# Will this change to a Trainium2 kernel pass its check?

The kernel runs 3 model parts in a row (gpt2xl, stablelm, starcoder3) on the 8 cores of one Trainium2 chip. It is written with Tile and Bass and kept as a source tree under src/, which a build step joins into one file. The check builds it, runs it in the instruction-level simulator with the race detector on, and compares the outputs with a reference. The source before the change passes.

## The change

~~~diff
--- a/src/common/arena.py
+++ b/src/common/arena.py
@@ -11,17 +11,27 @@
 def meet(a, b):
     early, late = sorted((a, b), key=lambda i: (i.traced, i.first))
     return early.last >= late.first
-def place(items):
-    offsets, done = {}, []
-    for it in sorted(items, key=lambda i: (-(i.last - i.first + 1) * i.nbytes, i.name)):
+def first_fit(items):
+    offsets, done, height = {}, [], 0
+    for it in items:
         at = 0
         for other in sorted((o for o in done if meet(o, it)), key=lambda o: offsets[o.name]):
             if at + it.nbytes <= offsets[other.name]:
                 break
             at = max(at, offsets[other.name] + other.nbytes)
-        assert at + it.nbytes <= LIMIT, f"no room for {it.name}: {at} + {it.nbytes}"
         offsets[it.name] = at
+        height = max(height, at + it.nbytes)
         done.append(it)
+    return height, offsets
+def place(items):
+    tries = []
+    for weight in (0, 1, 2, 4, 8, 16, 64):
+        order = sorted(items, key=lambda i: (-(i.last - i.first + weight) * i.nbytes, i.name))
+        tries.append(first_fit(order))
+        order = sorted(items, key=lambda i: (-(i.last - i.first + 1) // (weight + 1), -i.nbytes, i.name))
+        tries.append(first_fit(order))
+    height, offsets = min(tries, key=lambda t: t[0])
+    assert height <= LIMIT, f"the plan needs {height} bytes a partition"
     return offsets
 class Arena:
     def __init__(self, tc, stack, items):
--- a/src/gpt2xl/attend.py
+++ b/src/gpt2xl/attend.py
@@ -6,11 +6,10 @@
     pieces = range(0, n, WIDE)
     high = k.arena.tile("high", [PARTS, 4, 2], F32)
     for h in range(4):
-        rows = heads.rows(h)
         for piece, a in enumerate(pieces):
             b = min(a + WIDE, n)
             ps = k.arena.acc()
-            nc.tensor.matmul(ps[:, : b - a], heads.q[h][rows, at], heads.k[h][rows, a:b], start=True, stop=b < n)
+            nc.tensor.matmul(ps[:, : b - a], heads.q[h][:, at], heads.k[h][:, a:b], start=True, stop=b < n)
             if b == n:
                 nc.tensor.matmul(ps[:, b - a - PARTS : b - a], c.ident[:], c.mask_qk[:], start=False, stop=True)
             nc.vector.tensor_reduce(high[:, h, piece : piece + 1], ps[:, : b - a], axis=ROW, op=ALU.max)
--- a/src/gpt2xl/finish.py
+++ b/src/gpt2xl/finish.py
@@ -6,12 +6,13 @@
         self.k, self.chunk, self.own = k, chunk, own
         self.total = k.arena.tile(chunk.name("total"), [PARTS, chunk.width], BF16)
         self.y = k.arena.tile(chunk.name("y0"), [PARTS, chunk.width], BF16)
-    def reduce(self, part):
+    def pull(self, part):
         turns = self.chunk.turns
         pull(self.k, [
             reduce(self.total[t::turns], part[:, t, :], "R (S p) (g c) -> S (g p) c", g=self.chunk.groups)
             for t in range(turns)
         ])
+    def add(self):
         self.k.nc.vector.tensor_add(self.y[:], self.total[:], self.own.x1[:])
     def store(self):
         k, chunk = self.k, self.chunk
--- a/src/gpt2xl/plan.py
+++ b/src/gpt2xl/plan.py
@@ -42,17 +42,16 @@
     out += [Item(f"w_up{b}", 4 * UP, BF16, "qkv0", "up1") for b in range(3)]
     out += [Item(f"w_down{i}", 2 * D, BF16, "qkv1", "down1", traced="qkv0") for i in range(3)]
     return out + [Item(f"{n}{h}", T, BF16, "ln1", "att1") for n in "qk" for h in range(4)]
-LIVES = (("qkv1", "proj0", "up0", "down0", "up1"), ("att1", "proj1", "up1", "down1", "out3"))
-def of_chunk(c, att, proj, up, down, end):
+LIVES = (("qkv1", "proj0", "att1", "up0", "down0", "up1"), ("att1", "proj1", "down0", "up1", "down1", "out3"))
+def of_chunk(c, att, proj, norm, up, down, end):
     n = c.n
-    after_norm = "up0" if c.index == 0 else "up1"
     rows = [
-        ("avg", PARTS, F32, "ln1", proj), ("x_own", c.width, BF16, "ln1", proj), ("x1", c.width, F32, proj, end),
+        ("avg", PARTS, F32, "ln1", norm), ("x_own", c.width, BF16, "ln1", proj), ("x1", c.width, F32, proj, end),
         ("hT", KT * c.tokens, BF16, "ln1", "qkv0" if c.index == 0 else "qkv1"),
         ("send_pair", CORES * n, BF16, att, proj), ("send_rest", CORES * n, BF16, att, proj),
         ("mix_pair", CORES * n, BF16, att, proj), ("mix_third", (CORES + 1) * n, BF16, att, proj),
-        ("mix_shared", n, BF16, "ln1", proj), ("h2_own", MAIN_KT * n, BF16, proj, after_norm),
-        ("h2_own_tail", 4 * n, BF16, proj, after_norm), ("h2", CORES * MAIN_KT * n, BF16, proj, up),
+        ("mix_shared", n, BF16, "ln1", proj), ("h2_own", MAIN_KT * n, BF16, norm, up),
+        ("h2_own_tail", 4 * n, BF16, norm, up), ("h2", CORES * MAIN_KT * n, BF16, norm, up),
         ("h2_tail", CORES * n, BF16, "ln1", up), ("hidden", len(UP_TILES) * c.tokens, BF16, up, down),
         ("part", c.turns * D, BF16, down, end), ("total", c.width, BF16, down, end), ("y0", c.width, BF16, down, end),
     ]
--- a/src/schedule.py
+++ b/src/schedule.py
@@ -80,9 +80,11 @@
         )
         with scope("att0"):
             first = chain(attend.all_maxima(k, FIRST, heads), attend.Mix(k, FIRST, heads, self.swap[0].sources()).run())
-            drain(weave(chain(take(values, 2), norm.flip(rows, self.hT[1], 256)), take(first, 3)))
-            drain(weave(chain(keys, values), first, (1, 2)))
+            drain(weave(norm.flip(rows, self.hT[1], 256), take(first, 3)))
+            drain(weave(keys, first, (1, 3)))
             self.swap[0].run()
+        with scope("max1"):
+            drain(weave(values, attend.all_maxima(k, SECOND, heads), (1, 3)))
     def second_chunk(self):
         k, scope, heads = self.k, self.k.nc.named_scope, self.heads
         own = self.own
@@ -93,17 +95,23 @@
             drain(project(k, FIRST, self.wo, self.swap[0], own[0]))
         self.w2 = load2.Weights(k)
         k.stream.issue(*self.w2.in_loads(), *self.w2.down_loads())
-        attention = chain(attend.all_maxima(k, SECOND, heads), attend.Mix(k, SECOND, heads, self.swap[1].sources()).run())
+        attention = attend.Mix(k, SECOND, heads, self.swap[1].sources()).run()
         with scope("att1"):
-            drain(take(attention, 1))
+            drain(take(attention, 2))
             rows = self.norm2[0].rows(own[0].x1)
-            drain(take(attention, 2))
+            drain(take(attention, 8))
             self.norm2[0].flip(rows, self.small.groups)
             self.norm2[0].share()
             drain(attention)
-            self.swap[1].run()
+            wait = self.swap[1].run()
         self.finish = [Finish(k, c, o) for c, o in zip(CHUNKS, own)]
         self.mlp = [mlp.Mlp(k, c, self.w, n, self.small.later) for c, n in zip(CHUNKS, self.norm2)]
+        self.w3, self.cache = load3.Weights(k), Cache(k)
+        first, *rest = self.w3.in_loads()
+        k.stream.issue(first, after=wait)
+        k.stream.issue(*rest)
+        for pair in range(2):
+            self.cache.load_keys(pair)
         with scope("up0"):
             self.mlp[0].prepare()
             drain(self.mlp[0].up())
@@ -124,28 +132,25 @@
         with scope("up1"):
             self.mlp[1].prepare()
             up = self.mlp[1].up()
-            self.finish[0].reduce(self.mlp[0].part)
+            self.finish[0].pull(self.mlp[0].part)
+            self.finish[0].add()
             drain(take(up, 3))
             rows = self.stable.rows(self.finish[0].y)
             drain(take(up, 1))
             self.stable.flip(rows, self.small)
-            wait = self.stable.share()
-            self.w3 = load3.Weights(k)
-            self.cache = Cache(k)
-            first, *rest = self.w3.in_loads()
-            k.stream.issue(first, after=wait)
-            k.stream.issue(*rest)
-            self.raw = [self.cache.load_keys(pair) for pair in range(6)]
-            k.stream.issue(self.cache.value_load(), *self.w3.o_loads())
+            self.stable.share()
+            drain(take(up, 1))
+            drain(self.cache.turn_and_load((0, 1)))
             self.finish[0].store()
             drain(up)
         with scope("gate2"):
             self.w2.pad()
-            drain(self.mlp2.gate_up())
+            drain(weave(self.mlp2.gate_up(), self.cache.turn_and_load((2, 3)), (2, 2)))
+            k.stream.issue(self.cache.value_load(), *self.w3.o_loads())
         self.finish[0].write(k.nc.scalar)
         self.finish2.residual(self.finish[0].every)
         with scope("down2"):
-            drain(self.mlp2.down())
+            drain(weave(self.mlp2.down(), self.cache.turn_and_load((4, 5)), (2, 1)))
     def last(self):
         k, scope = self.k, self.k.nc.named_scope
         with scope("down1"):
@@ -164,18 +169,21 @@
             own = qkv3.project(k, self.w3, self.norm3.h, self.small.rows3)
             new = qkv3.NewRows(k, own)
             drain(down)
-            self.finish[1].reduce(self.mlp[1].part)
-            self.finish[1].store()
-        with scope("cache3"):
-            for pair in range(6):
-                drain(self.cache.flip(pair, self.raw[pair]))
         with scope("turn3"):
             qkv3.turn(k, new, self.small.rows3, self.pad, self.cache.keys)
+            self.finish[1].pull(self.mlp[1].part)
         with scope("att3"):
-            own = attend3.run(k, self.pad, self.cache, new)
-        self.finish[1].write(k.nc.scalar)
+            attend = attend3.Attend(k, self.pad, self.cache, new)
+            steps = attend.run()
+            drain(take(steps, 1))
+            self.finish[1].add()
+            self.finish[1].store()
+            drain(steps)
         with scope("out3"):
-            out3.run(k, own, self.w3, self.small.rows3, x)
+            every, wait = out3.share(k, attend.own)
+            y = out3.project(k, every, self.w3, self.small.rows3, x)
+            self.finish[1].write(k.nc.sync)
+            out3.store(k, y)
 def run(k):
     p = Program(k)
     x = p.start()
--- a/src/starcoder3/attend.py
+++ b/src/starcoder3/attend.py
@@ -54,21 +54,24 @@
     out = k.arena.tile("mix3", [PARTS, PARTS], BF16)
     nc.vector.tensor_scalar_mul(out[rows, :], ps[rows, 0:PARTS], reciprocal)
     return out
-def run(k, pad, cache, new):
-    nc = k.nc
-    own = k.arena.tile("mix3_own", [PARTS, HEADS, SEQS], BF16)
-    for first in range(0, PAIRS, BATCH):
-        pairs = range(first, min(first + BATCH, PAIRS))
-        count = len(pairs) * SLOT
-        rows = slice(0, count)
-        tiles = scores(k, pairs, pad, cache.keys)
-        p, reciprocal = softmax(k, rows, tiles)
-        pt = flip(k, count, p)
-        m = mix(k, pairs, pt, cache, new, reciprocal, rows)
-        ps = k.arena.flip()
-        nc.tensor.transpose(ps[:, 0:count], m[rows, :], k.consts.ident[0:count, 0:count])
-        for j, pair in enumerate(pairs):
-            b, g = pair // KV, pair % KV
-            nc.vector.tensor_copy(own[:, g * GROUP : (g + 1) * GROUP, b], ps[:, j * SLOT : j * SLOT + GROUP])
-    return own
+class Attend:
+    def __init__(self, k, pad, cache, new):
+        self.k, self.pad, self.cache, self.new = k, pad, cache, new
+        self.own = k.arena.tile("mix3_own", [PARTS, HEADS, SEQS], BF16)
+    def run(self):
+        k, nc = self.k, self.k.nc
+        for first in range(0, PAIRS, BATCH):
+            pairs = range(first, min(first + BATCH, PAIRS))
+            count = len(pairs) * SLOT
+            rows = slice(0, count)
+            tiles = scores(k, pairs, self.pad, self.cache.keys)
+            p, reciprocal = softmax(k, rows, tiles)
+            pt = flip(k, count, p)
+            m = mix(k, pairs, pt, self.cache, self.new, reciprocal, rows)
+            ps = k.arena.flip()
+            nc.tensor.transpose(ps[:, 0:count], m[rows, :], k.consts.ident[0:count, 0:count])
+            for j, pair in enumerate(pairs):
+                b, g = pair // KV, pair % KV
+                nc.vector.tensor_copy(self.own[:, g * GROUP : (g + 1) * GROUP, b], ps[:, j * SLOT : j * SLOT + GROUP])
+            yield
 
--- a/src/starcoder3/cache.py
+++ b/src/starcoder3/cache.py
@@ -4,19 +4,18 @@
 PER_BANK = 8
 class Cache:
     def __init__(self, k):
-        self.k = k
+        self.k, self.raw = k, {}
         self.keys = k.arena.tile("k_t", [PARTS, PAIRS, PAST + 4], BF16)
         self.values = k.arena.tile("v3", [PARTS, PAIRS, TILES, PARTS], BF16)
     def _source(self, name, pair):
         return self.k.ins["starcoder3_" + name][pair // KV, pair % KV].rearrange("(p t) e -> p t e", t=TILES)
-    def load_keys(self, pair):
-        raw = self.k.arena.tile("k_raw", [PARTS, TILES, PARTS], BF16)
-        self.k.stream.issue(Load([raw], [(raw[:], self._source("k_past", pair))]))
-        return raw
+    def load_keys(self, pair, after=None):
+        self.raw[pair] = raw = self.k.arena.tile("k_raw", [PARTS, TILES, PARTS], BF16)
+        self.k.stream.issue(Load([raw], [(raw[:], self._source("k_past", pair))]), after=after)
     def value_load(self):
         return Load([self.values], [(self.values[:, pair], self._source("v_past", pair)) for pair in range(PAIRS)])
-    def flip(self, pair, raw):
-        k, nc = self.k, self.k.nc
+    def flip(self, pair):
+        k, nc, raw = self.k, self.k.nc, self.raw[pair]
         for a in range(0, TILES, PER_BANK):
             n = min(PER_BANK, TILES - a)
             ps = k.arena.flip()
@@ -25,4 +24,9 @@
             copy = nc.vector.tensor_copy if a else nc.scalar.copy
             copy(self.keys[:, pair, a * PARTS : (a + n) * PARTS], ps[:, 0 : n * PARTS])
             yield
+    def turn_and_load(self, pairs):
+        for pair in pairs:
+            yield from self.flip(pair)
+            if pair + 2 < PAIRS:
+                self.load_keys(pair + 2)
 
--- a/src/starcoder3/out.py
+++ b/src/starcoder3/out.py
@@ -11,10 +11,12 @@
     x = k.arena.tile("x3", [B, QC], BF16)
     nc.scalar.dma_start(x[:], wide[:, ds(k.rank * QC, QC)])
     return x
-def run(k, own, w, small, x):
+def share(k, own):
+    every = k.arena.tile("mix3_every", [PARTS, CORES, HEADS, SEQS], BF16)
+    wait = exchange(k, [gather(every[:].rearrange("p r h b -> p r (h b)"), own[:].rearrange("p h b -> p (h b)"), "R p f -> S p R f")])
+    return every, wait
+def project(k, every, w, small, x):
     nc = k.nc
-    every = k.arena.tile("mix3_every", [PARTS, CORES, HEADS, SEQS], BF16)
-    exchange(k, [gather(every[:].rearrange("p r h b -> p r (h b)"), own[:].rearrange("p h b -> p (h b)"), "R p f -> S p R f")])
     mix = k.arena.tile("mix3_t", [PARTS, HEADS, B], BF16)
     nc.vector.tensor_copy(mix[:].rearrange("p h (r b) -> p r h b", r=CORES), every[:])
     ps = k.arena.acc()
@@ -24,7 +26,9 @@
     nc.tensor.matmul(ps[0:B, 0:QC], small.ones[:], small.row(QC + 2 * KC, QC), start=False, stop=True)
     y = k.arena.tile("y2_own", [B, QC], BF16)
     nc.vector.tensor_tensor(y[:], ps[0:B, 0:QC], x[:], ALU.add)
+    return y
+def store(k, y):
     out = k.arena.tile("y2", [B, CORES, QC], BF16)
     exchange(k, [gather(out[:], y[:], "R p c -> S p R c")])
-    nc.sync.dma_start(k.outs[2][:, :].rearrange("s (r c) -> s r c", r=CORES), out[:])
+    k.nc.sync.dma_start(k.outs[2][:, :].rearrange("s (r c) -> s r c", r=CORES), out[:])
 
--- a/src/starcoder3/plan.py
+++ b/src/starcoder3/plan.py
@@ -9,13 +9,13 @@
         Item("cos_sin", 2, BF16, "ln1", "qkv3"),
         Item("turn_m", PARTS, BF16, "ln1", "qkv3"),
         Item("turn_s", PARTS, BF16, "ln1", "qkv3"),
-        *[Item(f"w_q3_{i}", KT // 2 * QC, BF16, "gate2", "qkv3", traced="up1") for i in range(2)],
-        Item("w_k3", KT * KC, BF16, "gate2", "qkv3", traced="up1"),
-        Item("w_v3", KT * KC, BF16, "gate2", "qkv3", traced="up1"),
-        *[Item(f"w_o3_{i}", HEADS // 2 * QC, BF16, "down2", "out3", traced="up1") for i in range(2)],
-        Item("k_raw", TILES * PARTS, BF16, "down2", "att3", bufs=PAIRS, traced="up1"),
-        Item("k_t", PAIRS * (PAST + 4), BF16, "qkv3", "att3"),
-        Item("v3", PAIRS * TILES * PARTS, BF16, "gate2", "att3", traced="up1"),
+        *[Item(f"w_q3_{i}", KT // 2 * QC, BF16, "down0", "qkv3", traced="up0") for i in range(2)],
+        Item("w_k3", KT * KC, BF16, "down0", "qkv3", traced="up0"),
+        Item("w_v3", KT * KC, BF16, "down0", "qkv3", traced="up0"),
+        *[Item(f"w_o3_{i}", HEADS // 2 * QC, BF16, "down2", "out3", traced="gate2") for i in range(2)],
+        Item("k_raw", TILES * PARTS, BF16, "down0", "down2", bufs=2, traced="up0"),
+        Item("k_t", PAIRS * (PAST + 4), BF16, "up1", "att3"),
+        Item("v3", PAIRS * TILES * PARTS, BF16, "gate2", "att3"),
         Item("n3_rows", PREV // 4, BF16, "down1", "down1"),
         Item("n3_temp", 16 * ODD, F32, "down1", "down1"),
         Item("h3_own", KT * ODD, BF16, "down1", "qkv3"),
~~~

## Review

The diff replaces place in src/common/arena.py, whose key used last - first + 1, by orders with weight 0 to 64, and it moves many lifetimes in two plans. This look, taken from that hunk, asks how Item, meet, LIMIT and Arena.tile turn a planned lifetime into an address.

~~~text
$ cat -n src/common/arena.py | sed -n '1,75p'
1	from src.common.types import BANK, BF16, F32, PARTS, size_of
2	from src.phases import INDEX
3	LIMIT = 207 * 1024
4	class Item:
5	    def __init__(self, name, elements, dtype, first, last, bufs=1, traced=None):
6	        self.name, self.bufs = name, bufs
7	        self.traced = INDEX[traced or first]
8	        self.each = (elements * size_of(dtype) + 31) // 32 * 32
9	        self.nbytes = self.each * bufs
10	        self.first, self.last = INDEX[first], INDEX[last]
11	def meet(a, b):
12	    early, late = sorted((a, b), key=lambda i: (i.traced, i.first))
13	    return early.last >= late.first
14	def place(items):
15	    offsets, done = {}, []
16	    for it in sorted(items, key=lambda i: (-(i.last - i.first + 1) * i.nbytes, i.name)):
17	        at = 0
18	        for other in sorted((o for o in done if meet(o, it)), key=lambda o: offsets[o.name]):
19	            if at + it.nbytes <= offsets[other.name]:
20	                break
21	            at = max(at, offsets[other.name] + other.nbytes)
22	        assert at + it.nbytes <= LIMIT, f"no room for {it.name}: {at} + {it.nbytes}"
23	        offsets[it.name] = at
24	        done.append(it)
25	    return offsets
26	class Arena:
27	    def __init__(self, tc, stack, items):
28	        self.items = {i.name: i for i in items}
29	        assert len(self.items) == len(items)
30	        self.offsets = place(items)
31	        self.pool = stack.enter_context(tc.sbuf_pool(name="arena", bufs=1))
32	        self.psum = stack.enter_context(tc.psum_pool(name="psum", bufs=2))
33	    def tile(self, name, shape, dtype):
34	        item, elements = self.items[name], 1
35	        for d in shape[1:]:
36	            elements *= d
37	        used = (elements * size_of(dtype) + 31) // 32 * 32
38	        assert used == item.each or (used < item.each and item.bufs == 1), (name, shape)
39	        return self.pool.tile(list(shape), dtype, name=name, tag=name, bufs=item.bufs, offset=self.offsets[name])
40	    def acc(self):
41	        return self.psum.tile([PARTS, BANK // 4], F32, name="acc", tag="acc", bufs=6)
42	    def flip(self, dtype=BF16):
43	        return self.psum.tile([PARTS, BANK // size_of(dtype)], dtype, name="flip" + str(size_of(dtype)), tag="flip", bufs=2)
~~~

src/common/arena.py lines 11 to 13 and 33 to 39 show that two items may share bytes when the item traced first ends before the other begins, with ties broken by first, and that the offset is fixed per name. This look, from the first plan hunk, asks which phases src/gpt2xl/plan.py gives to the tiles around up0, att1 and down0.

~~~text
$ cat -n src/gpt2xl/plan.py | sed -n '1,75p'
1	from src.common.arena import Item
2	from src.common.types import BF16, CORES, F32, PARTS, WIDE
3	from src.gpt2xl.config import CHUNKS, COL, D, HD, KT, MAIN_KT, T, UP, UP_TILES
4	def shared():
5	    out = [
6	        Item("ident", PARTS, BF16, "ln1", "end"),
7	        Item("mask_qk", PARTS, BF16, "ln1", "att1"),
8	        Item("mask_kq", PARTS, BF16, "ln1", "att1"),
9	        Item("eps", 1, F32, "ln1", "qkv1"),
10	        Item("vec_first_rows", PARTS, BF16, "ln1", "ln1"),
11	        Item("vec_first", 30, F32, "ln1", "qkv1"),
12	        Item("same32", PARTS, F32, "ln1", "qkv1"),
13	        Item("same64", PARTS, F32, "ln1", "qkv1"),
14	        Item("b_v", 4 * HD, BF16, "ln1", "qkv1"),
15	        Item("x", D, BF16, "ln1", "qkv1", bufs=3),
16	        Item("ln1_n", D, BF16, "ln1", "qkv1", bufs=3),
17	        Item("ln1_bn", 24, F32, "ln1", "qkv1", bufs=2),
18	        Item("ln1_mv", 4, F32, "ln1", "qkv1", bufs=2),
19	        Item("ln1_rstd", 2, F32, "ln1", "qkv1", bufs=2),
20	        Item("w_q", KT * 4 * HD, BF16, "ln1", "qkv1"),
21	        Item("w_k", KT * 4 * HD, BF16, "ln1", "qkv1"),
22	        Item("w_v", KT * 4 * HD, BF16, "ln1", "qkv1"),
23	        Item("wo_pair0", 4 * D, BF16, "ln1", "proj1"),
24	        Item("wo_pair1", 4 * D, BF16, "ln1", "proj1"),
25	        Item("wo_third", CORES // 2 * D, BF16, "ln1", "proj1"),
26	        Item("wo_shared", D, BF16, "ln1", "proj1"),
27	        Item("w_up_tail", UP, BF16, "qkv0", "up1"),
28	        Item("w_down_last", D, BF16, "qkv0", "down1"),
29	        Item("v_ones", T // PARTS * 4 * PARTS, BF16, "ln1", "att1"),
30	        Item("high", 8, F32, "qkv1", "att1", bufs=2),
31	        Item("low", 32, BF16, "qkv1", "att1", bufs=2),
32	        Item("prob", WIDE, BF16, "qkv1", "att1", bufs=4),
33	        Item("rec", WIDE, F32, "qkv1", "att1", bufs=2),
34	        Item("ln2_m", 2, F32, "proj0", "down0", bufs=2),
35	        Item("ln2_bn", 12, F32, "proj0", "down0", bufs=2),
36	        Item("ln2", 4, F32, "proj0", "down0", bufs=2),
37	        Item("ln2_newton", 4, F32, "proj0", "down0", bufs=2),
38	        Item("ln2_rows", 2 * COL, BF16, "proj0", "down0"),
39	        Item("ln2_temp", MAIN_KT * 32, F32, "proj0", "down0"),
40	        Item("ln2_tail_temp", PARTS, F32, "proj0", "down0"),
41	    ]
42	    out += [Item(f"w_up{b}", 4 * UP, BF16, "qkv0", "up1") for b in range(3)]
43	    out += [Item(f"w_down{i}", 2 * D, BF16, "qkv1", "down1", traced="qkv0") for i in range(3)]
44	    return out + [Item(f"{n}{h}", T, BF16, "ln1", "att1") for n in "qk" for h in range(4)]
45	LIVES = (("qkv1", "proj0", "up0", "down0", "up1"), ("att1", "proj1", "up1", "down1", "out3"))
46	def of_chunk(c, att, proj, up, down, end):
47	    n = c.n
48	    after_norm = "up0" if c.index == 0 else "up1"
49	    rows = [
50	        ("avg", PARTS, F32, "ln1", proj), ("x_own", c.width, BF16, "ln1", proj), ("x1", c.width, F32, proj, end),
51	        ("hT", KT * c.tokens, BF16, "ln1", "qkv0" if c.index == 0 else "qkv1"),
52	        ("send_pair", CORES * n, BF16, att, proj), ("send_rest", CORES * n, BF16, att, proj),
53	        ("mix_pair", CORES * n, BF16, att, proj), ("mix_third", (CORES + 1) * n, BF16, att, proj),
54	        ("mix_shared", n, BF16, "ln1", proj), ("h2_own", MAIN_KT * n, BF16, proj, after_norm),
55	        ("h2_own_tail", 4 * n, BF16, proj, after_norm), ("h2", CORES * MAIN_KT * n, BF16, proj, up),
56	        ("h2_tail", CORES * n, BF16, "ln1", up), ("hidden", len(UP_TILES) * c.tokens, BF16, up, down),
57	        ("part", c.turns * D, BF16, down, end), ("total", c.width, BF16, down, end), ("y0", c.width, BF16, down, end),
58	    ]
59	    return [Item(c.name(name), *rest) for name, *rest in rows]
60	def items():
61	    return shared() + [item for c, lives in zip(CHUNKS, LIVES) for item in of_chunk(c, *lives)]
~~~

Line 2 of src/common/arena.py imports INDEX from src/phases.py, and Arena takes its Item entries as an argument, so the lifetimes are set elsewhere. This look, from line 2 and line 5, asks what the phase order is and which Item rows outside the gpt2xl plan, over the whole of src/, name which phases.

~~~text
$ grep -rnE 'Item\(|INDEX|PHASES|place\(|Arena\(' src
src/starcoder3/plan.py:6:        Item("avg3", PARTS, F32, "ln1", "down1"),
src/starcoder3/plan.py:7:        Item("bias_rows", 2 * QC + 2 * KC, BF16, "ln1", "out3"),
src/starcoder3/plan.py:8:        Item("ones_row", B, BF16, "ln1", "out3"),
src/starcoder3/plan.py:9:        Item("cos_sin", 2, BF16, "ln1", "qkv3"),
src/starcoder3/plan.py:10:        Item("turn_m", PARTS, BF16, "ln1", "qkv3"),
src/starcoder3/plan.py:11:        Item("turn_s", PARTS, BF16, "ln1", "qkv3"),
src/starcoder3/plan.py:12:        *[Item(f"w_q3_{i}", KT // 2 * QC, BF16, "gate2", "qkv3", traced="up1") for i in range(2)],
src/starcoder3/plan.py:13:        Item("w_k3", KT * KC, BF16, "gate2", "qkv3", traced="up1"),
src/starcoder3/plan.py:14:        Item("w_v3", KT * KC, BF16, "gate2", "qkv3", traced="up1"),
src/starcoder3/plan.py:15:        *[Item(f"w_o3_{i}", HEADS // 2 * QC, BF16, "down2", "out3", traced="up1") for i in range(2)],
src/starcoder3/plan.py:16:        Item("k_raw", TILES * PARTS, BF16, "down2", "att3", bufs=PAIRS, traced="up1"),
src/starcoder3/plan.py:17:        Item("k_t", PAIRS * (PAST + 4), BF16, "qkv3", "att3"),
src/starcoder3/plan.py:18:        Item("v3", PAIRS * TILES * PARTS, BF16, "gate2", "att3", traced="up1"),
src/starcoder3/plan.py:19:        Item("n3_rows", PREV // 4, BF16, "down1", "down1"),
src/starcoder3/plan.py:20:        Item("n3_temp", 16 * ODD, F32, "down1", "down1"),
src/starcoder3/plan.py:21:        Item("h3_own", KT * ODD, BF16, "down1", "qkv3"),
src/starcoder3/plan.py:22:        Item("h3_every", CORES * KT * ODD, BF16, "down1", "qkv3"),
src/starcoder3/plan.py:23:        Item("h3", KT * B, BF16, "down1", "qkv3"),
src/starcoder3/plan.py:24:        Item("qkv_own", QC + 2 * KC, BF16, "qkv3", "att3"),
src/starcoder3/plan.py:25:        Item("q_rows", CORES * QC, BF16, "qkv3", "att3"),
src/starcoder3/plan.py:26:        Item("k_rows", CORES * KC, BF16, "qkv3", "att3"),
src/starcoder3/plan.py:27:        Item("v_new", SEQS * CORES * KC, BF16, "qkv3", "att3"),
src/starcoder3/plan.py:28:        Item("q_t", (HEADS + KV) * 4, BF16, "qkv3", "att3"),
src/starcoder3/plan.py:29:        Item("q_pad", PAIRS * SLOT, BF16, "ln1", "att3"),
src/starcoder3/plan.py:30:        Item("p3", TILES * PARTS + 4, BF16, "att3", "att3", bufs=2),
src/starcoder3/plan.py:31:        Item("pt3", (TILES + 1) * PARTS, BF16, "att3", "att3", bufs=2),
src/starcoder3/plan.py:32:        Item("high3", 3, F32, "att3", "att3", bufs=2),
src/starcoder3/plan.py:33:        Item("low3", 4, F32, "att3", "att3", bufs=2),
src/starcoder3/plan.py:34:        Item("sums3", 8, F32, "att3", "att3", bufs=2),
src/starcoder3/plan.py:35:        Item("mix3", PARTS, BF16, "att3", "att3", bufs=2),
src/starcoder3/plan.py:36:        Item("mix3_own", HEADS * SEQS, BF16, "att3", "out3"),
src/starcoder3/plan.py:37:        Item("mix3_every", CORES * HEADS * SEQS, BF16, "att3", "out3"),
src/starcoder3/plan.py:38:        Item("mix3_t", HEADS * B, BF16, "out3", "out3"),
src/starcoder3/plan.py:39:        Item("x3", QC, BF16, "down1", "out3"),
src/starcoder3/plan.py:40:        Item("y2_own", QC, BF16, "out3", "end"),
src/starcoder3/plan.py:41:        Item("y2", CORES * QC, BF16, "out3", "end"),
src/starcoder3/plan.py:42:    ] + [Item("n3_" + n, s, F32, "down1", "down1") for n, s in (("bn", 12), ("m", 2), ("stats", 4), ("stats_newton", 4))]
src/common/arena.py:2:from src.phases import INDEX
src/common/arena.py:7:        self.traced = INDEX[traced or first]
src/common/arena.py:10:        self.first, self.last = INDEX[first], INDEX[last]
(114 lines in all)
~~~

src/gpt2xl/plan.py lines 8 to 61 gave phases by name and the list of Item rows gave the starcoder3 rows, but the index of phases and the stablelm rows were beyond the 40 lines shown. From the mlp2 name of the diff, this look asks for the stablelm rows.

~~~text
$ grep -rnE 'Item\(|ORDER|INDEX|"ln1", "qkv0"|^for |"(gate2|down2)"|^P[A-Z]+ =|enumerate' src/stablelm/plan.py
6:        Item("avg2_a", PARTS, F32, "ln1", "up1"),
7:        Item("avg2_b", PARTS, F32, "ln1", "up1"),
8:        Item("x2", COL, BF16, "ln1", "down1"),
9:        Item("n2_rows", PREV_COL, BF16, "up1", "up1"),
10:        Item("n2_temp", 12 * OWN, F32, "up1", "up1"),
11:        Item("h2s_own", MAIN_KT * OWN, BF16, "up1", "gate2"),
12:        Item("h2s_tail", 4 * OWN, BF16, "up1", "gate2"),
13:        Item("h2s_dup16", OWN, BF16, "up1", "gate2"),
14:        Item("h2s_dup48", OWN, BF16, "up1", "gate2"),
15:        Item("h2s", CORES * MAIN_KT * OWN, BF16, "up1", "gate2"),
16:        Item("h2s_mixed", CORES * OWN, BF16, "up1", "gate2"),
17:        Item("w_in2_dup", 3 * 2 * HID, BF16, "up0", "gate2", traced="att1"),
18:        Item("w_in2_mixed", 2 * HID, BF16, "up0", "gate2", traced="att1"),
19:        Item("tanh2", T, F32, "gate2", "gate2", bufs=2),
20:        Item("silu2", T, F32, "gate2", "gate2", bufs=2),
21:        Item("hidden2", (TILES + 1) * TURNS * PARTS, BF16, "up1", "down2"),
22:        Item("part2", TURNS * D, BF16, "down2", "down1"),
23:        Item("total2", COL, BF16, "down2", "down1"),
24:        Item("y1", COL, BF16, "down2", "qkv3"),
26:    out += [Item(f"w_in2_{b}", 4 * 2 * HID, BF16, "att1", "gate2") for b in range(3)]
27:    out += [Item(f"w_down2_{i}", 3 * D, BF16, "up0", "down2", traced="att1") for i in range(2)]
28:    return out + [Item("n2_" + n, s, F32, "up1", "up1") for n, s in (("bn", 12), ("a", 2), ("b", 2), ("stats", 4), ("stats_newton", 4))]
~~~

src/stablelm/plan.py lines 17, 18 and 27 give the second model's weights an early trace phase and a later first phase, just as the starcoder3 hunk does for w_q3, w_k3 and w_v3; the index itself was not shown. This look, from line 2 of src/common/arena.py, asks for the order of the phases.

~~~text
$ cat -n src/phases.py | sed -n '1,40p'
1	ORDER = (
2	    "ln1", "qkv0", "qkv1", "proj0", "att1", "up0", "proj1", "down0", "up1", "gate2", "down2", "down1", "qkv3", "att3",
3	    "out3", "end",
4	)
5	INDEX = {name: i for i, name in enumerate(ORDER)}
~~~

src/phases.py lines 1 to 5 give the order ... proj0, att1, up0, proj1, down0, up1, gate2 and so on, so w_in2_dup (traced att1, first up0) may share bytes with a tile whose last phase is att1. This look, from the src/schedule.py hunks, asks in what order those tiles are traced.

~~~text
$ cat -n src/schedule.py | sed -n '56,135p'
56	        k, scope, heads, att = self.k, self.k.nc.named_scope, self.heads, self.att
57	        with scope("ln1"):
58	            norm = Norm(k, self.small.first)
59	            rows = norm.pair([t[:] for t in x])
60	            x = [load_x(k, t) for t in (2, 3)]
61	            k.stream.issue(att.load("v"))
62	            self.small.first.flip()
63	            drain(norm.flip(rows, self.hT[0], 0))
64	            rows = norm.pair([t[:] for t in x])
65	            x = [load_x(k, t) for t in (4, 5)]
66	            k.stream.issue(*self.wo.loads())
67	            k.stream.issue(*(o.load() for o in self.own), *self.small.later_loads())
68	        with scope("qkv0"):
69	            drain(qkv.project_qk(k, FIRST, att.q, self.hT[0], heads, heads.q, self.small.first, "b_q"))
70	            drain(qkv.project_qk(k, FIRST, att.key, self.hT[0], heads, heads.k, self.small.first, "b_k"))
71	            drain(norm.flip(rows, self.hT[1], 0))
72	            drain(qkv.project_v(k, FIRST, att.v, self.hT[0], heads, self.small.value_bias))
73	            rows = norm.pair([t[:] for t in x])
74	        self.prepare()
75	        k.stream.issue(*self.w.up_loads(), *self.w.down_loads())
76	        values = qkv.project_v(k, SECOND, att.v, self.hT[1], heads, self.small.value_bias)
77	        keys = chain(
78	            qkv.project_qk(k, SECOND, att.q, self.hT[1], heads, heads.q, self.small.first, "b_q"),
79	            qkv.project_qk(k, SECOND, att.key, self.hT[1], heads, heads.k, self.small.first, "b_k"),
80	        )
81	        with scope("att0"):
82	            first = chain(attend.all_maxima(k, FIRST, heads), attend.Mix(k, FIRST, heads, self.swap[0].sources()).run())
83	            drain(weave(chain(take(values, 2), norm.flip(rows, self.hT[1], 256)), take(first, 3)))
84	            drain(weave(chain(keys, values), first, (1, 2)))
85	            self.swap[0].run()
86	    def second_chunk(self):
87	        k, scope, heads = self.k, self.k.nc.named_scope, self.heads
88	        own = self.own
89	        with scope("proj0"):
90	            self.small.flip()
91	            self.w.scale_bias()
92	            self.small.rows3.rotation()
93	            drain(project(k, FIRST, self.wo, self.swap[0], own[0]))
94	        self.w2 = load2.Weights(k)
95	        k.stream.issue(*self.w2.in_loads(), *self.w2.down_loads())
96	        attention = chain(attend.all_maxima(k, SECOND, heads), attend.Mix(k, SECOND, heads, self.swap[1].sources()).run())
97	        with scope("att1"):
98	            drain(take(attention, 1))
99	            rows = self.norm2[0].rows(own[0].x1)
100	            drain(take(attention, 2))
101	            self.norm2[0].flip(rows, self.small.groups)
102	            self.norm2[0].share()
103	            drain(attention)
104	            self.swap[1].run()
105	        self.finish = [Finish(k, c, o) for c, o in zip(CHUNKS, own)]
106	        self.mlp = [mlp.Mlp(k, c, self.w, n, self.small.later) for c, n in zip(CHUNKS, self.norm2)]
107	        with scope("up0"):
108	            self.mlp[0].prepare()
109	            drain(self.mlp[0].up())
110	        with scope("proj1"):
111	            drain(project(k, SECOND, self.wo, self.swap[1], own[1]))
112	        with scope("down0"):
113	            down = self.mlp[0].down()
114	            drain(take(down, 1))
115	            rows = self.norm2[1].rows(own[1].x1)
116	            drain(take(down, 2))
117	            self.norm2[1].flip(rows, self.small.groups)
118	            self.norm2[1].share()
119	            drain(down)
120	    def middle(self):
121	        k, scope = self.k, self.k.nc.named_scope
122	        self.mlp2 = Mlp2(k, self.w2, self.stable)
123	        self.mlp2.prepare()
124	        with scope("up1"):
125	            self.mlp[1].prepare()
126	            up = self.mlp[1].up()
127	            self.finish[0].reduce(self.mlp[0].part)
128	            drain(take(up, 3))
129	            rows = self.stable.rows(self.finish[0].y)
130	            drain(take(up, 1))
131	            self.stable.flip(rows, self.small)
132	            wait = self.stable.share()
133	            self.w3 = load3.Weights(k)
134	            self.cache = Cache(k)
135	            first, *rest = self.w3.in_loads()
~~~

src/schedule.py lines 94 to 103 trace the second model's weights before the scope att1, so attention's tiles there come later in trace. This look, from the attend.py hunk that drops heads.rows(h), asks where these tiles are allocated and what fills the rows outside heads.rows.

~~~text
$ grep -rnE 'rows\(|arena\.tile\("(high|low|prob|rec|v_ones)|memset|heads\.[qkv]|tile\(f"|^def |^class |yield|split|augment|f"\{' src/gpt2xl/attend.py
3:def maxima(k, i, heads):
7:    high = k.arena.tile("high", [PARTS, 4, 2], F32)
9:        rows = heads.rows(h)
13:            nc.tensor.matmul(ps[:, : b - a], heads.q[h][rows, at], heads.k[h][rows, a:b], start=True, stop=b < n)
18:            yield
19:    low = k.arena.tile("low", [PARTS, 32], BF16)
20:    nc.vector.memset(low[:, 4:32], 0.0)
22:    yield
26:        out = heads.q[h][heads.max_rows(h, 32), at]
31:def all_maxima(k, chunk, heads):
33:        yield from maxima(k, i, heads)
34:class Mix:
44:        nc.tensor.matmul(ps[:, :n], heads.k[h][:, j * PARTS : (j + 1) * PARTS], heads.q[h][:, q0 : chunk.end], start=True, stop=not diagonal)
47:        p = k.arena.tile("prob", [PARTS, WIDE], BF16)
51:        self.k.nc.tensor.matmul(out[:, at : self.chunk.tokens], self.heads.v[:, j, h, :], p[:, :n], start=j == 0, stop=j == self.last)
54:        rec = k.arena.tile("rec", [HD, WIDE], F32)
68:            yield
~~~

src/gpt2xl/attend.py lines 13, 20, 26 and 44 show maxima written into heads.max_rows later and prob and rec allocated inside Mix at lines 47 and 54. This look, from line 9 and the diff's issue, exchange and pull, asks who sets the other rows of heads.q and heads.k and where the stream and exchanges stand.

~~~text
$ grep -rnE 'max_rows\(|def rows\(self, h|class Heads|self\.[qk]\[|(self\.[qk]|[qk]|t|tile)\[.*memset|memset\(.*(q|k|h)\[|class Stream|def issue|def (exchange|pull|gather|reduce)|after|class Stream|def release|wait_ge|sem_|semaphore|\.then_inc|tile_critical|min_val|f"q|add_dep|priority' src
src/starcoder3/qkv.py:26:            scatter(self.q[:], qkv[:, 0:QC], rows),
src/schedule.py:136:            k.stream.issue(first, after=wait)
src/common/stream.py:5:class Stream:
src/common/stream.py:9:        self.ring = [k.tc.alloc_semaphore(f"stream{i}") for i in range(self.RING)]
src/common/stream.py:11:    def issue(self, *loads, queue=None, after=None):
src/common/stream.py:16:            with self.k.tc.tile_critical(name=f"stream{self.count}", done=done) as section:
src/common/stream.py:18:                    (queue or self.k.nc.sync).dma_start(dst, src).then_inc(sem, 16)
src/common/stream.py:19:            if after is not None:
src/common/stream.py:20:                hold(self.k, section, after, "bulk loads keep off an exchange")
src/common/stream.py:21:                after = None
src/common/exchange.py:9:    def issue(self, cc, sem, local=None):
src/common/exchange.py:14:def gather(out, src, pattern, **sizes):
src/common/exchange.py:18:def reduce(out, src, pattern, **sizes):
src/common/exchange.py:20:def exchange(k, moves, name="exchange"):
src/common/exchange.py:26:def pull(k, moves):
src/common/exchange.py:31:        mine = cc.wait_inc(done, k.nc.gpsimd.remote_dma_broadcast_local_sem_inc * len(moves), acquire=outs, block_collective=True)
src/gpt2xl/plan.py:48:    after_norm = "up0" if c.index == 0 else "up1"
src/gpt2xl/plan.py:54:        ("mix_shared", n, BF16, "ln1", proj), ("h2_own", MAIN_KT * n, BF16, proj, after_norm),
src/gpt2xl/plan.py:55:        ("h2_own_tail", 4 * n, BF16, proj, after_norm), ("h2", CORES * MAIN_KT * n, BF16, proj, up),
src/gpt2xl/finish.py:9:    def reduce(self, part):
src/gpt2xl/attend.py:26:        out = heads.q[h][heads.max_rows(h, 32), at]
src/gpt2xl/qkv.py:3:class Heads:
src/gpt2xl/qkv.py:6:        self.q = [tile(f"q{h}", [PARTS, T], BF16) for h in range(4)]
src/gpt2xl/qkv.py:11:            other = self.max_rows(h, HD)
src/gpt2xl/qkv.py:12:            nc.gpsimd.memset(self.q[h][other, :], 0.0)
src/gpt2xl/qkv.py:13:            nc.gpsimd.memset(self.k[h][other, :], 0.0)
src/gpt2xl/qkv.py:14:            nc.gpsimd.tensor_copy(self.k[h][self.max_rows(h, 32), :], k.consts.ident[0:32, h : h + 1].to_broadcast([32, T]))
src/gpt2xl/qkv.py:15:    def rows(self, h):
src/gpt2xl/qkv.py:17:    def max_rows(self, h, count):
src/stablelm/finish.py:21:    def reduce(self, part):
~~~

src/gpt2xl/qkv.py lines 11 to 14 clear the other rows of q over the tile and give k a finite pattern, so the extra contraction rows add zero until line 26 of attend.py writes the maxima. This look, from lines 9 to 21 of src/common/stream.py, asks how loads, ring semaphores and after are ordered.

~~~text
$ cat -n src/common/stream.py | sed -n '1,40p'
1	from src.common.order import hold
2	class Load:
3	    def __init__(self, tiles, pairs):
4	        self.tiles, self.pairs = tiles, pairs
5	class Stream:
6	    RING = 12
7	    def __init__(self, k):
8	        self.k = k
9	        self.ring = [k.tc.alloc_semaphore(f"stream{i}") for i in range(self.RING)]
10	        self.count = 0
11	    def issue(self, *loads, queue=None, after=None):
12	        for load in loads:
13	            sem = self.ring[self.count % self.RING]
14	            self.count += 1
15	            done = {(sem, 16 * len(load.pairs)): [t[:] for t in load.tiles]}
16	            with self.k.tc.tile_critical(name=f"stream{self.count}", done=done) as section:
17	                for dst, src in load.pairs:
18	                    (queue or self.k.nc.sync).dma_start(dst, src).then_inc(sem, 16)
19	            if after is not None:
20	                hold(self.k, section, after, "bulk loads keep off an exchange")
21	                after = None
~~~

src/common/stream.py lines 6 to 18 put loads on nc.sync, unless another queue is given, with a ring of 12 semaphores, and lines 19 to 21 apply after when it is not None. Since the placement hunk picks a new layout, this look asks for the constants that set the byte sizes of the Item rows over the whole of src/.

~~~text
$ grep -rnE '^[A-Z][A-Z_0-9, ]* = |^ +self\.(n|width|tokens|turns|groups|index) = |CHUNKS = |Chunk\(' src
src/starcoder3/config.py:2:B, D, PREV = 24, 3072, 2048
src/starcoder3/config.py:3:PAST = 1408
src/starcoder3/config.py:4:HD, KV, GROUP = 128, 2, 12
src/starcoder3/config.py:5:HEADS = KV * GROUP
src/starcoder3/config.py:6:EPS = 1e-05
src/starcoder3/config.py:7:SCALE = 0.088388348
src/starcoder3/config.py:8:KT = D // PARTS
src/starcoder3/config.py:9:OWN = 24
src/starcoder3/config.py:10:ODD = OWN // 2
src/starcoder3/config.py:11:SEQS = B // CORES
src/starcoder3/config.py:12:PAIRS = SEQS * KV
src/starcoder3/config.py:13:QC = D // CORES
src/starcoder3/config.py:14:KC = KV * HD // CORES
src/starcoder3/config.py:15:TILES = PAST // PARTS
src/starcoder3/config.py:16:SLOT = 32
src/starcoder3/config.py:17:COL = PREV // 4
src/starcoder3/config.py:18:BLOCKS = COL // PARTS
src/starcoder3/config.py:21:SHARDS = {
src/starcoder3/cache.py:4:PER_BANK = 8
src/starcoder3/attend.py:3:KEYS = PAST + 1
src/starcoder3/attend.py:4:BATCH = 4
src/starcoder3/attend.py:5:PIECES = [(a, min(a + WIDE, KEYS)) for a in range(0, KEYS, WIDE)]
src/starcoder3/qkv.py:4:WIDTH = QC + 2 * KC
src/schedule.py:20:FIRST, SECOND = CHUNKS
src/common/arena.py:3:LIMIT = 207 * 1024
src/common/order.py:2:SYNC = mybir.DependencyInfo(mybir.DependencyClass.Sync, mybir.DependencyReason.DATA)
src/common/exchange.py:2:GROUPS = [list(range(CORES))]
src/common/types.py:2:BF16 = mybir.dt.bfloat16
src/common/types.py:3:F32 = mybir.dt.float32
src/common/types.py:4:I32 = mybir.dt.int32
src/common/types.py:5:ALU = mybir.AluOpType
src/common/types.py:6:ACT = mybir.ActivationFunctionType
src/common/types.py:7:ROW = mybir.AxisListType.X
src/common/types.py:9:CORES = 8
src/common/types.py:10:PARTS = 128
src/common/types.py:11:BANK = 2048
src/common/types.py:12:WIDE = 512
src/common/types.py:13:ALL = ("core_a", "core_b", "hbm")
src/common/types.py:14:NEG = -float(2**30)
src/common/norms.py:2:MAGIC = 0x5F3759DF
(91 lines in all)
~~~

The constants gave PAST, TILES, PAIRS and QC, while those of the gpt2xl and stablelm files fell beyond the lines shown. Since prob is rewritten in att1 after the w_in2_dup load is traced, this look, from offset= on line 39 of src/common/arena.py, asks what Tile does when tiles at fixed offsets overlap.

~~~text
$ grep -rnE 'fixed offset|overlap.*(tile|slot|tag|release)|(tile|slot|tag|release).*overlap|explicit offset|`offset`|offset=|\boffset: |(waits?|wait) for .*releas|released (when|after|once)|released at|releases (a|the|its) (tile|slot)' docs
(library or docs, not printed)
~~~

The Tile page, docs/trainium-docs/programming-models/02-tile.md line 48, said that where tiles placed with offset= overlap, Tile holds the first write of one until those written before it there are no longer used. src/common/arena.py line 3 leaves 211968 bytes and the diff makes w_q3, k_raw and k_t live in up1, so this look asks for the remaining size constants.

~~~text
$ grep -rnE '^(D|T|KT|UP|COL|HID|MAIN_KT|UP_TILES|PREV_COL|TURNS|TILES|OWN|N|DIN|PREV|CHUNKS|FIRST)\b.* = |^[A-Z_]+, [A-Z_0-9, ]* = [0-9]|class Chunk|Chunk\(|self\.(width|turns|n|tokens)\b.* = |def (width|turns|n|tokens)\b|return self\.(tokens|n)\b|return .*// (CORES|self)' src
src/starcoder3/config.py:2:B, D, PREV = 24, 3072, 2048
src/starcoder3/config.py:4:HD, KV, GROUP = 128, 2, 12
src/starcoder3/config.py:8:KT = D // PARTS
src/starcoder3/config.py:9:OWN = 24
src/starcoder3/config.py:15:TILES = PAST // PARTS
src/starcoder3/config.py:17:COL = PREV // 4
src/schedule.py:20:FIRST, SECOND = CHUNKS
src/common/vectors.py:41:        self.k, self.name, self.width, self.sources = k, name, width, {}
src/gpt2xl/config.py:2:T, D, FF = 768, 1600, 6400
src/gpt2xl/config.py:3:HEADS, HD = 25, 64
src/gpt2xl/config.py:6:KT = 13
src/gpt2xl/config.py:11:UP = FF // CORES
src/gpt2xl/config.py:12:UP_TILES = [PARTS] * (UP // PARTS) + [UP % PARTS]
src/gpt2xl/config.py:13:COL = 400
src/gpt2xl/config.py:16:MAIN_KT = 4 * BLOCKS
src/gpt2xl/config.py:22:class Chunk:
src/gpt2xl/config.py:25:        self.tokens = end - start
src/gpt2xl/config.py:26:        self.n = self.tokens // CORES
src/gpt2xl/config.py:29:        self.width = D // self.groups
src/gpt2xl/config.py:31:        self.turns = self.n * CORES // PARTS
src/gpt2xl/config.py:34:CHUNKS = (
src/gpt2xl/config.py:35:    Chunk(0, 0, 256, ((0, 0, 24), (24, 192, 8))),
src/gpt2xl/config.py:36:    Chunk(1, 256, 768, ((0, 256, 64),)),
src/stablelm/config.py:2:T, D, FF = 192, 2048, 5632
src/stablelm/config.py:3:PREV = 1600
src/stablelm/config.py:6:OWN = T // CORES
src/stablelm/config.py:8:HID = FF // CORES
src/stablelm/config.py:9:TILES = HID // PARTS
src/stablelm/config.py:11:TURNS = 2
src/stablelm/config.py:13:COL = D // 4
src/stablelm/config.py:14:BLOCKS, PREV_COL, TAIL = 3, 400, 16
src/stablelm/config.py:15:MAIN_KT = 15
~~~

The last grep gave tokens 256 and 512, T 192, MAIN_KT 15 and HID 704: w_in2_dup takes 8448 bytes, w_in2_mixed 2816, prob 4 x 1024 = 4096, rec 2 x 2048 = 4096. The chosen addresses, Swap.run's return, the exchanges and ring reuse stay open. The question left is whether the new layout puts a weight load on bytes that attention rewrites.

## Verdict

1. The change replaces the single order of place by fourteen and keeps the lowest layout, moves keys, the loads of w3.in_loads() and the first two k_past loads earlier and the v3 and w_o3 loads later, and splits the maxima from attention.
2. Full-height maxima: src/gpt2xl/qkv.py 11-14 clears the other q rows and fills k; attend.py 26 writes maxima later. Closed.
3. Memory: up1 now also holds w_q3, w_k3, w_v3 (21504 bytes), k_raw (5632) and k_t (16960). The LIMIT is 211968; a fit is likely but tight. Open.
4. Heaviest: schedule.py 94-95 issues w_in2_dup and w_in2_mixed before att1, while Mix allocates prob and rec again inside att1 (attend.py 47 and 54). src/stablelm/plan.py 17-18 says traced att1, first up0; prob and rec end at att1. By arena.py 11-13, 4 >= 5 is false, so sharing is allowed. For tiles placed with offset=, Tile makes a first write wait for the last use of the tiles written before on those bytes. Shared bytes could make prob wait for gate2, which needs attention: a cycle. What prevented it before was likely the old addresses, not a rule; the new minimum height favours sharing. The address itself was not computed, so this remains weighed as likely.
5. Loads: the order of the later k_raw loads follows turn_and_load. Swap.run's return and exchange handshakes were not read. Open, weighed lower.
6. Outcome: likely a cycle of waits at the build.

Forecast: deadlock.

## The check

~~~text
tile_stack_gpt2xl_stablelm_starcoder3.py: 39 modules, 1690 lines
E   concourse.bass_interp.DeadlockException: Deadlock detected!
E   Tile w_in2_dup_1214 (needed by I-3120, InstRemoteWaitInc from src/common/stream.py:16) is waiting for a slot of tag 'w_in2_dup' (without tag= or offset=, a tile's tag is its name) of pool 'arena' (bufs=1); live tiles on the bytes of that tag's free slots: avg0_603, k1_183, k2_184, k3_185, q0_178, q1_179.
E   If tiles on the same bytes must be live at the same time, give one of them other bytes, for example with offset= or a larger ring window.
Core 0 deadlocked waiting for tile slot w_in2_dup_1214 (space=SB, bytes=1081344, tag=Some("w_in2_dup_arena_102")) in I-3120
(cores stuck: [0]; every core's waits and its program are in check.log)
1 failed
~~~

## Finding the cause

The run answered the open question in part: w_in2_dup waits for avg0, q0, q1, k1, k2 and k3, and neither prob nor rec is named. This look, from I-3120 in that message, asks what check.log records of the waits and which unissued work stands behind that instruction.

~~~text
$ grep -rnE 'I-3120|I-31[12][0-9]\b|w_in2_dup|avg0_603|[Ww]aiting|stuck|blocked|head of' check.log
2:Core 0, ins I-3121, InstNoOp from src/common/stream.py:16 deadlocked waiting for instruction I-3120, InstRemoteWaitInc from src/common/stream.py:16 to start in instruction I-3121
3:Core 0, ins I-1234, BassTileCriticalSection from src/common/stream.py:16 deadlocked waiting for instruction I-3121, InstNoOp from src/common/stream.py:16 to start in instruction I-1234
4:Core 0, ins I-1234, BassTileCriticalSection from src/common/stream.py:16 deadlocked waiting for instruction I-3120, InstRemoteWaitInc from src/common/stream.py:16 to start in instruction I-1234
5:Core 0, ins I-1237, InstRemoteWaitInc from src/common/stream.py:16 deadlocked waiting for instruction I-3120, InstRemoteWaitInc from src/common/stream.py:16 to complete in instruction I-1237
6:Core 0, ins I-1237, InstRemoteWaitInc from src/common/stream.py:16 deadlocked waiting for instruction I-1234, BassTileCriticalSection from src/common/stream.py:16 to start in instruction I-1237
7:Core 0, ins I-3122, InstNoOp from src/common/stream.py:16 deadlocked waiting for instruction I-1234, BassTileCriticalSection from src/common/stream.py:16 to start in instruction I-3122
8:Core 0, ins I-3122, InstNoOp from src/common/stream.py:16 deadlocked waiting for instruction I-1237, InstRemoteWaitInc from src/common/stream.py:16 to start in instruction I-3122
9:Core 0, ins I-3123, InstRemoteWaitInc from src/common/stream.py:16 deadlocked waiting for instruction I-1237, InstRemoteWaitInc from src/common/stream.py:16 to complete in instruction I-3123
10:Core 0, ins I-3123, InstRemoteWaitInc from src/common/stream.py:16 deadlocked waiting for instruction I-3122, InstNoOp from src/common/stream.py:16 to start in instruction I-3123
11:Core 0, ins I-3125, InstRemoteWaitInc from src/common/stream.py:16 deadlocked waiting for instruction I-3123, InstRemoteWaitInc from src/common/stream.py:16 to start in instruction I-3125
12:Core 0, ins I-3126, InstNoOp from src/common/stream.py:16 deadlocked waiting for instruction I-3125, InstRemoteWaitInc from src/common/stream.py:16 to start in instruction I-3126
13:Core 0, ins I-3126, InstNoOp from src/common/stream.py:16 deadlocked waiting for instruction I-3122, InstNoOp from src/common/stream.py:16 to start in instruction I-3126
14:Core 0, ins I-1239, BassTileCriticalSection from src/common/stream.py:16 deadlocked waiting for instruction I-3125, InstRemoteWaitInc from src/common/stream.py:16 to start in instruction I-1239
15:Core 0, ins I-1239, BassTileCriticalSection from src/common/stream.py:16 deadlocked waiting for instruction I-3126, InstNoOp from src/common/stream.py:16 to start in instruction I-1239
16:Core 0, ins I-1250, InstRemoteWaitInc from src/common/stream.py:16 deadlocked waiting for instruction I-3125, InstRemoteWaitInc from src/common/stream.py:16 to complete in instruction I-1250
[cut]
~~~

The log showed I-3120 at src/common/stream.py:16 ahead of section I-1234, whose wait I-1237 and later stream instructions follow in one chain; it did not show which reader of q0 or avg0 is stuck. This look asks which waits outside the stream name a stream or exchange instruction as their blocker.

~~~text
$ grep -rnE 'from src/gpt2xl/[a-z0-9_]+\.py:[0-9]+ deadlocked waiting for .* from src/common/(stream|exchange)|from src/common/exchange.py:[0-9]+ deadlocked waiting for .* from src/common/stream|from src/gpt2xl/(attend|norm)[a-z0-9_]*\.py:[0-9]+ deadlocked waiting for (.* from src/common|tile)' check.log
44:Core 0, ins I-1264, InstActivation from src/gpt2xl/attend.py:47 deadlocked waiting for instruction I-3135, InstRemoteWaitInc from src/common/stream.py:16 to start in instruction I-1264
81:Core 0, ins I-1299, InstMatmult from src/gpt2xl/attend.py:50 deadlocked waiting for instruction I-1282, InstMatmult from src/common/groups.py:20 to start in instruction I-1299
130:Core 0, ins I-1324, InstReciprocal from src/gpt2xl/attend.py:54 deadlocked waiting for instruction I-1298, InstTensorScalarPtr from src/common/norms.py:18 to start in instruction I-1324
241:Core 0, ins I-1378, InstReciprocal from src/gpt2xl/attend.py:54 deadlocked waiting for instruction I-1359, InstTensorTensor from src/common/groups.py:29 to start in instruction I-1378
494:Core 0, ins I-1505, InstMatmult from src/gpt2xl/mlp.py:18 deadlocked waiting for instruction I-1364, InstRemoteWaitInc from src/common/exchange.py:25 to complete in instruction I-1505
497:Core 0, ins I-1506, InstMatmult from src/gpt2xl/mlp.py:18 deadlocked waiting for instruction I-1364, InstRemoteWaitInc from src/common/exchange.py:25 to complete in instruction I-1506
500:Core 0, ins I-1507, InstMatmult from src/gpt2xl/mlp.py:18 deadlocked waiting for instruction I-1364, InstRemoteWaitInc from src/common/exchange.py:25 to complete in instruction I-1507
503:Core 0, ins I-1508, InstMatmult from src/gpt2xl/mlp.py:18 deadlocked waiting for instruction I-1364, InstRemoteWaitInc from src/common/exchange.py:25 to complete in instruction I-1508
506:Core 0, ins I-1509, InstMatmult from src/gpt2xl/mlp.py:18 deadlocked waiting for instruction I-1364, InstRemoteWaitInc from src/common/exchange.py:25 to complete in instruction I-1509
509:Core 0, ins I-1510, InstMatmult from src/gpt2xl/mlp.py:18 deadlocked waiting for instruction I-1364, InstRemoteWaitInc from src/common/exchange.py:25 to complete in instruction I-1510
512:Core 0, ins I-1511, InstMatmult from src/gpt2xl/mlp.py:18 deadlocked waiting for instruction I-1364, InstRemoteWaitInc from src/common/exchange.py:25 to complete in instruction I-1511
515:Core 0, ins I-1512, InstMatmult from src/gpt2xl/mlp.py:18 deadlocked waiting for instruction I-1364, InstRemoteWaitInc from src/common/exchange.py:25 to complete in instruction I-1512
518:Core 0, ins I-1513, InstMatmult from src/gpt2xl/mlp.py:18 deadlocked waiting for instruction I-1364, InstRemoteWaitInc from src/common/exchange.py:25 to complete in instruction I-1513
521:Core 0, ins I-1514, InstMatmult from src/gpt2xl/mlp.py:18 deadlocked waiting for instruction I-1364, InstRemoteWaitInc from src/common/exchange.py:25 to complete in instruction I-1514
524:Core 0, ins I-1515, InstMatmult from src/gpt2xl/mlp.py:18 deadlocked waiting for instruction I-1364, InstRemoteWaitInc from src/common/exchange.py:25 to complete in instruction I-1515
[cut]
~~~

Line 44 answered it: activation I-1264 at src/gpt2xl/attend.py:47, the prob line, waits for I-3135 of the stream, behind I-3120 in the chain, while later attention waits on norm and groups. This look asks what else line 44's neighbourhood names: the load of section I-1256 and the first stuck matmul.

~~~text
$ cat -n check.log | sed -n '36,92p'
36	Core 0, ins I-1256, BassTileCriticalSection from src/common/stream.py:16 deadlocked waiting for instruction I-3135, InstRemoteWaitInc from src/common/stream.py:16 to start in instruction I-1256
37	Core 0, ins I-1256, BassTileCriticalSection from src/common/stream.py:16 deadlocked waiting for instruction I-3136, InstNoOp from src/common/stream.py:16 to start in instruction I-1256
38	Core 0, ins I-1259, InstRemoteWaitInc from src/common/stream.py:16 deadlocked waiting for instruction I-3135, InstRemoteWaitInc from src/common/stream.py:16 to complete in instruction I-1259
39	Core 0, ins I-1259, InstRemoteWaitInc from src/common/stream.py:16 deadlocked waiting for instruction I-1256, BassTileCriticalSection from src/common/stream.py:16 to start in instruction I-1259
40	Core 0, ins I-3137, InstNoOp from src/common/stream.py:16 deadlocked waiting for instruction I-1259, InstRemoteWaitInc from src/common/stream.py:16 to start in instruction I-3137
41	Core 0, ins I-3137, InstNoOp from src/common/stream.py:16 deadlocked waiting for instruction I-1256, BassTileCriticalSection from src/common/stream.py:16 to start in instruction I-3137
42	Core 0, ins I-3138, InstRemoteWaitInc from src/common/stream.py:16 deadlocked waiting for instruction I-1259, InstRemoteWaitInc from src/common/stream.py:16 to complete in instruction I-3138
43	Core 0, ins I-3138, InstRemoteWaitInc from src/common/stream.py:16 deadlocked waiting for instruction I-3137, InstNoOp from src/common/stream.py:16 to start in instruction I-3138
44	Core 0, ins I-1264, InstActivation from src/gpt2xl/attend.py:47 deadlocked waiting for instruction I-3135, InstRemoteWaitInc from src/common/stream.py:16 to start in instruction I-1264
45	Core 0, ins I-1268, InstActivation from src/gpt2xl/attend.py:47 deadlocked waiting for instruction I-1264, InstActivation from src/gpt2xl/attend.py:47 to start in instruction I-1268
46	Core 0, ins I-1270, InstMatmult from src/gpt2xl/attend.py:50 deadlocked waiting for instruction I-1264, InstActivation from src/gpt2xl/attend.py:47 to complete in instruction I-1270
47	Core 0, ins I-1272, InstMatmult from src/gpt2xl/attend.py:43 deadlocked waiting for instruction I-1270, InstMatmult from src/gpt2xl/attend.py:50 to start in instruction I-1272
48	Core 0, ins I-1273, InstMatmult from src/gpt2xl/attend.py:45 deadlocked waiting for instruction I-1270, InstMatmult from src/gpt2xl/attend.py:50 to start in instruction I-1273
49	Core 0, ins I-1273, InstMatmult from src/gpt2xl/attend.py:45 deadlocked waiting for instruction I-1272, InstMatmult from src/gpt2xl/attend.py:43 to start in instruction I-1273
50	Core 0, ins I-1275, InstActivation from src/gpt2xl/attend.py:47 deadlocked waiting for instruction I-1273, InstMatmult from src/gpt2xl/attend.py:45 to complete in instruction I-1275
51	Core 0, ins I-1275, InstActivation from src/gpt2xl/attend.py:47 deadlocked waiting for instruction I-1272, InstMatmult from src/gpt2xl/attend.py:43 to complete in instruction I-1275
[cut]
~~~

Lines 44 to 51 show prob's activation I-1264 waiting for I-3135 to start, and score and mix matmuls behind it; they do not show whether bytes or a rule create line 44. This look asks for dependency lines that name I-3135 or I-1264 with a reason.

~~~text
$ grep -rnE 'tile_follow.*I-(3135|1264|3120)|slot of tag|(Instruction|ins|name)[^,]*I-(3135|3120|1264)\b.*(engine|Engine|Activation|prob|wait|w_)|I-(3135|3120|1264)\b[^d]*(engine|Engine)|prob_[0-9]+.*w_(down2|in2)|live tiles' check.log
33:Core 0, ins I-3135, InstRemoteWaitInc from src/common/stream.py:16 deadlocked waiting for instruction I-3133, InstRemoteWaitInc from src/common/stream.py:16 to start in instruction I-3135
44:Core 0, ins I-1264, InstActivation from src/gpt2xl/attend.py:47 deadlocked waiting for instruction I-3135, InstRemoteWaitInc from src/common/stream.py:16 to start in instruction I-1264
45:Core 0, ins I-1268, InstActivation from src/gpt2xl/attend.py:47 deadlocked waiting for instruction I-1264, InstActivation from src/gpt2xl/attend.py:47 to start in instruction I-1268
46:Core 0, ins I-1270, InstMatmult from src/gpt2xl/attend.py:50 deadlocked waiting for instruction I-1264, InstActivation from src/gpt2xl/attend.py:47 to complete in instruction I-1270
6198:Core 0, ins I-2961, BassTilePoolBoundary (release boundary of pool psum) from src/common/kernel.py:18 deadlocked waiting for instruction I-1264, InstActivation from src/gpt2xl/attend.py:47 to complete in instruction I-2961
8023:Core 0, ins I-2962, BassTilePoolBoundary (release boundary of pool arena) from src/common/kernel.py:18 deadlocked waiting for instruction I-1264, InstActivation from src/gpt2xl/attend.py:47 to complete in instruction I-2962
10130:Core 0, ins I-3427, BassTileRelease from test_sim_stack_gpt2xl_stablelm_starcoder3.py::865 deadlocked waiting for instruction I-1264, InstActivation from src/gpt2xl/attend.py:47 to complete in instruction I-3427
10132:Core 0, ins I-3428, BassTileRelease from test_sim_stack_gpt2xl_stablelm_starcoder3.py::865 deadlocked waiting for instruction I-1264, InstActivation from src/gpt2xl/attend.py:47 to complete in instruction I-3428
11852:E   Tile w_in2_dup_1214 (needed by I-3120, InstRemoteWaitInc from src/common/stream.py:16) is waiting for a slot of tag 'w_in2_dup' (without tag= or offset=, a tile's tag is its name) of pool 'arena' (bufs=1); live tiles on the bytes of that tag's free slots: avg0_603, k1_183, k2_184, k3_185, q0_178, q1_179.
~~~

The log gave no reason for line 44, though its release lines at 10130 and 10132 name I-1264 as a user. This look, from load2.Weights at src/schedule.py line 94, asks in which order its loads come and how many transfers each holds, to name the tile of I-1256 and I-3135.

~~~text
$ grep -rnE . src/stablelm/load.py
1:from src.common.stream import Load
2:from src.common.types import BF16, PARTS
3:from src.stablelm.config import BLOCKS, D, HALF, HID, PREV, PREV_COL, TAIL, TILES
4:class Weights:
5:    def __init__(self, k):
6:        self.k, tile = k, k.arena.tile
7:        self.main = [tile(f"w_in2_{b}", [PARTS, 4, 2, HID], BF16) for b in range(BLOCKS)]
8:        self.dup = tile("w_in2_dup", [PARTS, 3, 2, HID], BF16)
9:        self.mixed = tile("w_in2_mixed", [PARTS, 2, HID], BF16)
10:        self.down = [tile(f"w_down2_{i}", [PARTS, 3, D], BF16) for i in range(2)]
11:    def rows(self, kt, i, cols):
12:        if kt < 4 * BLOCKS:
13:            return self.main[kt // 4][:, kt % 4, i, cols]
14:        return self.dup[:, kt - 4 * BLOCKS, i, cols] if kt < 4 * BLOCKS + 3 else self.mixed[:, i, cols]
15:    def in_loads(self):
16:        ws = [self.k.ins["stablelm_" + n] for n in ("w_gate", "w_up")]
17:        out = []
18:        for b in range(BLOCKS):
19:            src = [w[0:PREV, :].rearrange("(g c) n -> c g n", g=4)[b * PARTS : (b + 1) * PARTS] for w in ws]
20:            out.append(Load([self.main[b]], [(self.main[b][:, :, i, :], src[i]) for i in range(2)]))
21:        dup = [w[PREV : PREV + 3 * PARTS, :].rearrange("(b p) n -> p b n", p=PARTS) for w in ws]
22:        out.append(Load([self.dup], [(self.dup[:, :, i, :], dup[i]) for i in range(2)]))
23:        pairs = []
24:        for i, w in enumerate(ws):
25:            for g in range(4):
26:                end = (g + 1) * PREV_COL
27:                pairs.append((self.mixed[g * TAIL : (g + 1) * TAIL, i, :], w[end - TAIL : end, :]))
28:            pairs.append((self.mixed[4 * TAIL : PARTS, i, :], w[PREV + 3 * PARTS : D, :]))
29:        return out + [Load([self.mixed], pairs)]
30:    def down_loads(self):
31:        w, out = self.k.ins["stablelm_w_down"], []
32:        for i in range(2):
33:            full = 3 if i == 0 else TILES - 3
34:            a = 3 * i * PARTS
35:            pairs = [(self.down[i][:, 0:full, :], w[a : a + full * PARTS, :].rearrange("(m p) c -> p m c", p=PARTS))]
36:            if i == 1:
37:                pairs.append((self.down[1][0:HALF, 2, :], w[TILES * PARTS : HID, :]))
38:            out.append(Load([self.down[i]], pairs))
39:        return out
40:    def pad(self):
(41 lines in all)
~~~

src/stablelm/load.py lines 20 to 38 give w_in2_dup two transfers, w_in2_mixed ten, w_down2_0 one and w_down2_1 two, so I-3135, before the two-transfer section I-1256, likely belongs to w_down2_1. This look, from offset= at src/common/arena.py:39, asks whether line 44 can stem from shared bytes or from a rule of the waits.

~~~text
$ grep -rnE 'def wait_inc|def tile_critical|acquire(s|d)? .*(slot|tile|later|wait)|slot.*(program order|in order|earlier|acquire)|offset.*(slot|order|earlier|overlap|bytes)|prefetch|later (access|instruction)|instructions? (that|which) .*wait' lib/concourse/tile.py
(library or docs, not printed)
~~~

The grep pointed to wait_inc at line 727 of lib/concourse/tile.py and gave no rule on bytes. This look, from that line, asks which later instructions an unexecuted wait holds, so that line 44 of check.log can be put down to the wait or to prob sharing bytes with w_down2_1.

~~~text
$ cat -n lib/concourse/tile.py | sed -n '727,806p'
(library or docs, not printed)
~~~

The docstring of wait_inc names an SBUF write block in line 741, and src/common/arena.py line 8 rounds sizes to 32 bytes. This look asks how large such a block is.

~~~text
$ grep -rnE '[Ww]rite.?block|WRITE_BLOCK|64-byte|64 bytes' lib/concourse
(library or docs, not printed)
~~~

The grep pointed to line 35 of lib/concourse/isa_rust.pyi, which names a block size without its value, so the size stays unknown. This look, from line 8 of src/common/arena.py, asks whether the memory pages give the size of an SBUF write block, so that neighbours of 32-byte multiples can be ruled in or out.

~~~text
$ grep -rnE '[Ww]rite.?block|(32|64).?(B|byte|bytes)\b.*(align|write|partial|read-modify|granul|neighbo)|(align|granul|read-modify).*\b(32|64).?(B|bytes?)\b' docs
(library or docs, not printed)
~~~

The docs gave a 32-byte SBUF alignment and no size for a write block, so that cause stays unproved, while line 44 fits a slot handed out behind w_down2_1. This run is to find out whether keeping rotating tiles off later-traced loads, in meet of src/common/arena.py, breaks the cycle within 211968 bytes.

The message names w_in2_dup, whose load waits for avg0, q0, q1, k1, k2 and k3; scores in att1 still read q and k. src/schedule.py 94-95 issues w_in2 and w_down2 before att1, and check.log line 44 shows prob's activation I-1264 (src/gpt2xl/attend.py 47) behind I-3135, likely the slot wait before w_down2_1's section (src/stablelm/load.py 35-38), itself likely chained behind I-3120. So attention waits for the load that waits for attention. The likely reason for line 44 is shared bytes: meet in src/common/arena.py 11-13 compares prob's last, att1 (4), with w_down2_1's first, up0 (5), although prob is allocated afresh in att1 after that load is traced. The new place and the moved lifetimes likely brought both overlaps about.

~~~diff
--- a/src/common/arena.py
+++ b/src/common/arena.py
@@ -10,7 +10,7 @@
         self.first, self.last = INDEX[first], INDEX[last]
 def meet(a, b):
     early, late = sorted((a, b), key=lambda i: (i.traced, i.first))
-    return early.last >= late.first
+    return early.last >= (late.traced if early.bufs > 1 else late.first)
 def first_fit(items):
     offsets, done, height = {}, [], 0
     for it in items:
~~~

Likely the build passes attention, because prob, rec, high and low then get bytes apart from w_in2 and w_down2, while single tiles such as q and avg0 may still be shared. The main risk is the height: the new layout may exceed 211968 bytes, or a second order problem may appear after att1.

~~~text
tile_stack_gpt2xl_stablelm_starcoder3.py: 39 modules, 1690 lines
Relative error of output 0 in the simulator: 4.058e-03
Relative error of output 1 in the simulator: 5.713e-03
Relative error of output 2 in the simulator: 6.237e-03
1 passed
~~~

## Why

Tile's scheduler deadlocked at the build. The load of w_in2_dup, issued before att1, waited for bytes of avg0, q0, q1, k1, k2 and k3, while attention in att1 still reads q and k. In check.log line 44 the prob activation I-1264 waited for I-3135, a stream wait that, by the transfer counts, likely belongs to w_down2_1, loaded after w_in2_dup. The unchanged meet lets prob, ending at att1, share bytes with w_down2_1, traced at att1 but first at up0. Comparing with late.traced when early.bufs exceeds 1 passed; this can move other tiles too, so the runs do not isolate prob's overlap. In these runs the source before the change passed with the unchanged meet, the changed source deadlocked with it, and the changed source passed once meet was stricter for rotating tiles.

Read before the verdict: src/common/arena.py:1-75, src/gpt2xl/plan.py:1-75, src/phases.py:1-40, src/schedule.py:56-135, src/common/stream.py:1-40.
